# Will this change to a Trainium2 kernel pass its check?

The kernel runs 3 model parts in a row (unet, mamba780, pythia1b) on the 8 cores of one Trainium2 chip. It is written with Tile and Bass and kept as a source tree under src/, which a build step joins into one file. The check builds it, runs it in the instruction-level simulator with the race detector on, and compares the outputs with a reference. The source before the change passes.

## The change

~~~diff
--- a/src/common/arena.py
+++ b/src/common/arena.py
@@ -1,7 +1,7 @@
 from contextlib import contextmanager
 from src.common.kernel import BF, F32, P
 BASE, END = 16512, 229344
-SIZES = dict(CONST=8192, UW=33280, UG=23040, UA=19968, MO=9216, PK=49152, MA=27648, MW=28928, YT=7680, SPARE=5600)
+SIZES = dict(CONST=8192, UW=33280, UG=23040, UA=19968, MO=9216, PK=49152, MA=27648, MW=29568, YT=7680, SPARE=4960)
 START, _at = {}, BASE
 for _name, _size in SIZES.items():
     START[_name] = _at
--- /dev/null
+++ b/src/common/warm.py
@@ -0,0 +1,4 @@
+def warm(k, n, bank):
+    for _ in range(n):
+        k.pe.matmul(bank[:], k.sb["eye_bf"][:], k.sb["warm"][:])
+
--- a/src/mamba/config.py
+++ b/src/mamba/config.py
@@ -6,7 +6,7 @@
 CHUNKS = 10
 EXTRA = 4
 FOLD = ((0, 10, 128), (1, 11, 96), (8, 12, 16), (9, 13, 16))
-Z, U, BC, DT, WIDTH = 0, 384, 768, 1024, 1030
+Z, U, BC, DT, DT_END, WIDTH = 0, 384, 768, 1024, 1030, 1056
 EPS = 1e-5
 MASK = -(2.0**100)
 EIGHT = ("core_a", "core_b", "hbm")
--- a/src/mamba/prep.py
+++ b/src/mamba/prep.py
@@ -2,7 +2,7 @@
 from src.common.consts import repeat_table, second_table
 from src.common.kernel import ALU, BF
 from src.common.stream import RING, TURN, ring
-from src.mamba.config import FOLD, MASK
+from src.mamba.config import DT_END, FOLD, MASK
 from src.mamba.plan import L_BC, L_BCX, L_DT, L_DTX, L_U, L_UX, L_Z, L_ZX, vectors
 NVEC = 13
 def columns_begin(k):
@@ -56,11 +56,12 @@
     for i in (L_Z, L_ZX, L_U, L_UX, L_BC, L_BCX, L_DT, L_DTX):
         v.wait_ge(ring(k, i), TURN * (i // RING + 1))
     for ch in range(10):
-        v.tensor_scalar(s["win"][:, ch], s["win"][:, ch], s["gcol"][:, ch : ch + 1], None, ALU.mult).then_inc(k.sem("mp.w"), 1)
+        w = s["win"][:, ch, 0:DT_END]
+        v.tensor_scalar(w, w, s["gcol"][:, ch : ch + 1], None, ALU.mult).then_inc(k.sem("mp.w"), 1)
 def repeats(k):
     s, v = k.sb, k.dve
     v.wait_ge(k.sem("mp.w"), 10)
     for ch, x, rows in FOLD:
-        w = s["win"][0:rows, ch]
-        v.scalar_tensor_tensor(w, s["win"][0:rows, x], s["gcol"][0:rows, x : x + 1], w, ALU.mult, ALU.add).then_inc(k.sem("mp.w"), 1)
+        w = s["win"][0:rows, ch, 0:DT_END]
+        v.scalar_tensor_tensor(w, s["win"][0:rows, x, 0:DT_END], s["gcol"][0:rows, x : x + 1], w, ALU.mult, ALU.add).then_inc(k.sem("mp.w"), 1)
 
--- a/src/mamba/proj.py
+++ b/src/mamba/proj.py
@@ -1,5 +1,5 @@
 from src.common.exchange import arrival
-from src.mamba.config import CHUNKS, DT, MINE, WIDTH, Z
+from src.mamba.config import CHUNKS, DT, DT_END, MINE, Z
 from src.mamba.norm import GATHER
 def begin(k):
     for piece, value in (("A", 48), ("F", 96), ("B", 48)):
@@ -10,7 +10,7 @@
     s, pe = k.sb, k.pe
     for i in range(3):
         for ch in range(CHUNKS):
-            mm = pe.matmul(bank[:, 6 * i : 6 * i + 6], s["yT"][:, ch, 128 * i : 128 * i + 128], s["win"][:, ch, DT:WIDTH], start=(ch == 0), stop=(ch == 9))
+            mm = pe.matmul(bank[:, 6 * i : 6 * i + 6], s["yT"][:, ch, 128 * i : 128 * i + 128], s["win"][:, ch, DT:DT_END], start=(ch == 0), stop=(ch == 9))
     mm.then_inc(k.sem("mj.pe"), 1)
 def channels(k, bank, first):
     for ch in range(CHUNKS):
--- a/src/pythia/plan.py
+++ b/src/pythia/plan.py
@@ -8,7 +8,7 @@
 PLAN += pack("MA", 0, [("kp", (P, TOK, HEAD), BF)])
 PLAN += pack("UW", 0, [("wup", (P, CHUNKS, 128 * UP), BF)])
 PLAN += [("wdown", (P, UP, 2048), BF, "MW", 0), ("pwo", (P, 2, 2048), BF, "MW", 32768)]
-PLAN += pack("SPARE", 4352, [("prow", (NROWS, 128), BF), ("pcol", (P, NROWS), F32), ("rot", (64, 64), BF)])
+PLAN += pack("SPARE", 3712, [("prow", (NROWS, 128), BF), ("pcol", (P, NROWS), F32), ("rot", (64, 64), BF)])
 PLAN += pack("UA", 2560, [("xrow", (TOK, 128 * OWN), BF)])
 PLAN += pack("UA", 6400, [
     ("xh", (TOK, 128 * OWN), BF), ("xT", (P, CHUNKS, TOK), BF), ("ha", (P, CHUNKS, TOK), BF), ("hm", (P, CHUNKS, TOK), BF), ("pgain", (P, 4, CHUNKS, TOK), BF),
--- a/src/schedule.py
+++ b/src/schedule.py
@@ -1,6 +1,7 @@
 from src.common import arena, stream
 from src.common.exchange import PIECES, arrival, on_rank0_wait, sends_done
 from src.common.kernel import BF
+from src.common.warm import warm
 from src.common.tables import EXP, GELU, SILU, load_table
 from src.mamba import conv as m_conv, decay, gate, norm, output as m_output, plan as mamba, prep, proj, ssd
 from src.pythia import attention as p_attention, ffn, norm as p_norm, output as p_output, plan as pythia, prep as p_prep, qkv as p_qkv
@@ -17,24 +18,25 @@
     load.vectors(k)
     k.act.wait_ge(arrival(k, 0, "B"), 16)
     prep.dmas(k)
+    warm(k, 12, k.ps[7])
     conv.convolve1(k)
     after_gather(k, 0)
-    stream.issue(k, unet.L_C2, weights[unet.L_C2 : unet.EARLY])
-    stream.issue(k, pythia.L_KP, pythia.early(k))
+    stream.issue(k, unet.L_C2, weights[unet.L_C2 : unet.L_KS])
     conv.block2(k)
     prep.columns(k, k.ps[7])
     prep.diagonals(k)
     after_gather(k, 1)
-    stream.issue(k, unet.L_KS, weights[unet.EARLY :])
-    inputs = mamba.loads(k)
-    stream.issue(k, mamba.L_Z, inputs[0:2])
+    stream.issue(k, unet.L_KS, weights[unet.L_KS :])
+    stream.issue(k, pythia.L_KP, pythia.early(k))
+    warm(k, 12, k.ps[0])
     conv.convolve2(k)
     conv.block3(k)
     p_prep.dmas(k)
     after_gather(k, 2)
-    stream.issue(k, mamba.L_U, inputs[2:])
+    stream.issue(k, mamba.L_Z, mamba.loads(k))
     stream.issue(k, mamba.L_O, mamba.output_loads(k))
     stream.issue(k, pythia.L_K, pythia.resident(k, "k"))
+    warm(k, 14, k.ps[7])
     attention.run(k)
     conv.send(k, 3, "gB", 256)
     prep.gains(k)
@@ -42,67 +44,63 @@
     k.pe.wait_ge(k.sem("un.h"), 8)
     p_prep.columns(k, k.ps[5])
     p_prep.keys(k, (k.ps[0], k.ps[1]))
-    after_gather(k, 3)
-    stream.issue(k, pythia.L_Q, pythia.resident(k, "q"))
     output.project(k)
+    warm(k, 16, k.ps[7])
 def mamba_layer(k, y0):
     b = k.ps
     after_gather(k, 4)
-    stream.issue(k, pythia.L_V, pythia.resident(k, "vp"))
+    stream.issue(k, pythia.L_Q, pythia.resident(k, "qvp"))
     stream.issue(k, pythia.L_UP0, pythia.up(k, 0))
     stream.issue(k, pythia.L_UP1, pythia.up(k, 1))
     k.pe.wait_ge(k.sem("pk.ac"), 6)
     output.turn_rows(k)
     norm.squares(k)
     proj.begin(k)
-    got = output.send_rows(k, y0)
     proj.dt(k, b[0])
+    norm.sums(k, b[7])
     proj.channels(k, b[3], 384)
-    norm.sums(k, b[7])
-    for x in range(2):
-        proj.channels(k, b[1 + x], 768 + 128 * x)
+    proj.channels(k, b[1], 768)
+    decay.steps(k, b[0])
+    decay.cumulate(k, b[0])
+    decay.fades(k, 0, b[7])
+    proj.channels(k, b[2], 896)
+    decay.fades(k, 1, b[0])
     norm.spread(k, b[6])
-    decay.steps(k, b[0])
     m_conv.pad(k)
-    m_conv.scale(k, 2)
-    decay.cumulate(k, b[0])
-    for x in range(2):
+    for x in (2, 0, 1):
         m_conv.scale(k, x)
-    for m in (1, 2):
-        proj.channels(k, b[3 + m], 384 + 128 * m)
-    decay.fades(k, 0, b[7])
+    proj.channels(k, b[4], 512)
+    decay.fades(k, 2, b[7])
+    proj.channels(k, b[5], 640)
+    decay.fades(k, 3, b[0])
+    for x in (3, 4):
+        m_conv.scale(k, x)
+    m_conv.taps(k, 0)
+    decay.fades(k, 4, b[7])
+    m_conv.taps(k, 1)
     proj.gate(k, b[6], 2, "mn.dv", 2)
     gate.copy_z(k, 2, b[6])
-    for x in (3, 4):
-        m_conv.scale(k, x)
-    decay.fades(k, 1, b[0])
-    m_conv.taps(k, 0)
-    m_conv.taps(k, 1)
-    proj.gate(k, b[6], 1, "mg.z", 1)
-    decay.fades(k, 2, b[7])
-    gate.copy_z(k, 1, b[6])
-    m_conv.taps(k, 2)
-    decay.fades(k, 3, b[0])
-    proj.gate(k, b[6], 0, "mg.z", 2)
-    gate.copy_z(k, 0, b[6])
-    decay.fades(k, 4, b[7])
-    m_conv.taps(k, 3)
-    m_conv.taps(k, 4)
+    got = output.send_rows(k, y0)
+    for x in (2, 3, 4):
+        m_conv.taps(k, x)
     load_table(k, SILU)
     for x in range(5):
         m_conv.activate(k, x)
+    ssd.link(k, b[7])
+    proj.gate(k, b[6], 1, "mg.z", 1)
+    gate.copy_z(k, 1, b[6])
+    ssd.turn(k)
+    ssd.values(k)
     k.pe.wait_ge(k.sem("mf.ac"), 16)
     m_output.residual24(k, b[0])
-    k.pe.wait_ge(k.sem("mg.z"), 3)
-    m_output.residual(k, b[6])
+    proj.gate(k, b[6], 0, "mg.z", 2)
+    gate.copy_z(k, 0, b[6])
+    m_output.residual(k, b[3])
     k.sp.wait_ge(k.sem("mo.xp"), 1)
     k.sp.wait_ge(k.sem("mj.pe"), 9)
-    weights = pythia.last(k)
-    stream.issue(k, pythia.L_PO, weights[0:2])
-    ssd.link(k, b[7])
-    ssd.turn(k)
-    ssd.values(k)
+    stream.issue(k, pythia.L_PO, pythia.last(k)[0:2])
     gate.silu(k, 2)
+    k.pe.wait_ge(k.sem("mo.dv24"), 1)
     ssd.states(k, b[7], b[0])
     for c in (1, 0):
         gate.silu(k, c)
--- a/src/unet/load.py
+++ b/src/unet/load.py
@@ -34,6 +34,7 @@
     v.memset(s["ones_bf"][:], 1.0)
     v.memset(s["inv64"][:], 1.0 / 64)
     v.memset(s["neghalf"][:], -0.5)
+    v.memset(s["warm"][:], 0.0)
     v.memset(s["vec"][:, ZERO, :], 0.0)
     for g in ("gA", "gB"):
         v.memset(s[g][:, :, COL - 1 : COL], 0.0)
--- a/src/unet/plan.py
+++ b/src/unet/plan.py
@@ -48,12 +48,13 @@
     ("rec0", (P, 512), F32, "UA", 14944),
     ("rec1", (P, 128), F32, "UA", 16992),
     ("inv64", (P, 128), BF, "CONST", 3072),
+    ("warm", (P, 512), BF, "MA", 26496),
     ("neghalf", (P, 128), F32, "CONST", 3456),
     ("pt", (P, 2, 4, 512), BF, "UG", 0),
     ("ptc", (P, 4, 512), BF, "MA", 12288),
     ("yT", (P, CHUNKS, 384), BF, "YT", 0),
 ]
-L_C1, L_C2, L_Q, L_QS, L_K, EARLY, L_KS, L_V, L_VS, L_O = 0, 3, 6, 7, 8, 9, 10, 11, 12, 13
+L_C1, L_C2, L_Q, L_QS, L_K, L_KS, L_V, L_VS, L_O, EARLY = 0, 3, 6, 7, 8, 9, 10, 11, 12, 13
 LOADS = 14
 def _rows(dst, src):
     by = src.rearrange("(r q) n -> r q n", q=160)
~~~

## Review

The change moves loads, adds warm matmuls, widens WIDTH to 1056 and reorders the Mamba layer. The question for src/schedule.py lines 1 to 80 is what order stands around each changed line.

~~~text
$ cat -n src/schedule.py | sed -n '1,80p'
1	from src.common import arena, stream
2	from src.common.exchange import PIECES, arrival, on_rank0_wait, sends_done
3	from src.common.kernel import BF
4	from src.common.tables import EXP, GELU, SILU, load_table
5	from src.mamba import conv as m_conv, decay, gate, norm, output as m_output, plan as mamba, prep, proj, ssd
6	from src.pythia import attention as p_attention, ffn, norm as p_norm, output as p_output, plan as pythia, prep as p_prep, qkv as p_qkv
7	from src.unet import attention, conv, load, output, plan as unet
8	def after_gather(k, n):
9	    k.sp.wait_ge(arrival(k, n, "B"), 16 * (n // 2 + 1))
10	def unet_layer(k):
11	    load.dmas(k)
12	    weights = unet.loads(k)
13	    stream.issue(k, 0, weights[0 : unet.L_C2])
14	    load.turn(k)
15	    prep.columns_begin(k)
16	    conv.block1(k)
17	    load.vectors(k)
18	    k.act.wait_ge(arrival(k, 0, "B"), 16)
19	    prep.dmas(k)
20	    conv.convolve1(k)
21	    after_gather(k, 0)
22	    stream.issue(k, unet.L_C2, weights[unet.L_C2 : unet.EARLY])
23	    stream.issue(k, pythia.L_KP, pythia.early(k))
24	    conv.block2(k)
25	    prep.columns(k, k.ps[7])
26	    prep.diagonals(k)
27	    after_gather(k, 1)
28	    stream.issue(k, unet.L_KS, weights[unet.EARLY :])
29	    inputs = mamba.loads(k)
30	    stream.issue(k, mamba.L_Z, inputs[0:2])
31	    conv.convolve2(k)
32	    conv.block3(k)
33	    p_prep.dmas(k)
34	    after_gather(k, 2)
35	    stream.issue(k, mamba.L_U, inputs[2:])
36	    stream.issue(k, mamba.L_O, mamba.output_loads(k))
37	    stream.issue(k, pythia.L_K, pythia.resident(k, "k"))
38	    attention.run(k)
39	    conv.send(k, 3, "gB", 256)
40	    prep.gains(k)
41	    prep.repeats(k)
42	    k.pe.wait_ge(k.sem("un.h"), 8)
43	    p_prep.columns(k, k.ps[5])
44	    p_prep.keys(k, (k.ps[0], k.ps[1]))
45	    after_gather(k, 3)
46	    stream.issue(k, pythia.L_Q, pythia.resident(k, "q"))
47	    output.project(k)
48	def mamba_layer(k, y0):
49	    b = k.ps
50	    after_gather(k, 4)
51	    stream.issue(k, pythia.L_V, pythia.resident(k, "vp"))
52	    stream.issue(k, pythia.L_UP0, pythia.up(k, 0))
53	    stream.issue(k, pythia.L_UP1, pythia.up(k, 1))
54	    k.pe.wait_ge(k.sem("pk.ac"), 6)
55	    output.turn_rows(k)
56	    norm.squares(k)
57	    proj.begin(k)
58	    got = output.send_rows(k, y0)
59	    proj.dt(k, b[0])
60	    proj.channels(k, b[3], 384)
61	    norm.sums(k, b[7])
62	    for x in range(2):
63	        proj.channels(k, b[1 + x], 768 + 128 * x)
64	    norm.spread(k, b[6])
65	    decay.steps(k, b[0])
66	    m_conv.pad(k)
67	    m_conv.scale(k, 2)
68	    decay.cumulate(k, b[0])
69	    for x in range(2):
70	        m_conv.scale(k, x)
71	    for m in (1, 2):
72	        proj.channels(k, b[3 + m], 384 + 128 * m)
73	    decay.fades(k, 0, b[7])
74	    proj.gate(k, b[6], 2, "mn.dv", 2)
75	    gate.copy_z(k, 2, b[6])
76	    for x in (3, 4):
77	        m_conv.scale(k, x)
78	    decay.fades(k, 1, b[0])
79	    m_conv.taps(k, 0)
80	    m_conv.taps(k, 1)
~~~

In src/schedule.py after_gather(k, 3) stands before output.project at lines 45 to 47, and the change removes it. The question for lines 80 to 159 is what follows the reordered Mamba calls.

~~~text
$ cat -n src/schedule.py | sed -n '80,159p'
80	    m_conv.taps(k, 1)
81	    proj.gate(k, b[6], 1, "mg.z", 1)
82	    decay.fades(k, 2, b[7])
83	    gate.copy_z(k, 1, b[6])
84	    m_conv.taps(k, 2)
85	    decay.fades(k, 3, b[0])
86	    proj.gate(k, b[6], 0, "mg.z", 2)
87	    gate.copy_z(k, 0, b[6])
88	    decay.fades(k, 4, b[7])
89	    m_conv.taps(k, 3)
90	    m_conv.taps(k, 4)
91	    load_table(k, SILU)
92	    for x in range(5):
93	        m_conv.activate(k, x)
94	    k.pe.wait_ge(k.sem("mf.ac"), 16)
95	    m_output.residual24(k, b[0])
96	    k.pe.wait_ge(k.sem("mg.z"), 3)
97	    m_output.residual(k, b[6])
98	    k.sp.wait_ge(k.sem("mo.xp"), 1)
99	    k.sp.wait_ge(k.sem("mj.pe"), 9)
100	    weights = pythia.last(k)
101	    stream.issue(k, pythia.L_PO, weights[0:2])
102	    ssd.link(k, b[7])
103	    ssd.turn(k)
104	    ssd.values(k)
105	    gate.silu(k, 2)
106	    ssd.states(k, b[7], b[0])
107	    for c in (1, 0):
108	        gate.silu(k, c)
109	    ssd.inside(k, 2, b[4])
110	    ssd.carried(k, 2, b[7])
111	    gate.gate(k, 2, b[4])
112	    ssd.inside(k, 1, b[5])
113	    ssd.carried_pe(k, 1, b[0])
114	    ssd.inside(k, 0, b[3])
115	    gate.turn(k, 2, b[6])
116	    ssd.carried_dve(k, 1, b[0])
117	    on_rank0_wait(k, "un.rows", got)
118	    gate.send24(k)
119	    for c, bank, out in ((1, b[5], b[1]), (0, b[3], b[2])):
120	        gate.gate(k, c, bank)
121	        gate.turn(k, c, out)
122	    k.pe.wait_ge(k.sem("mg.out"), 1)
123	    m_output.last24(k, b[4])
124	    p_prep.gains(k)
125	    k.sp.wait_ge(k.sem("un.own"), 16)
126	    m_output.hand_over(k)
127	def pythia_layer(k, y1):
128	    b = k.ps
129	    load_table(k, EXP)
130	    k.pool.wait_ge(k.sem("mo.r"), 32)
131	    gate.send(k)
132	    k.sp.wait_ge(k.sem("mg.r"), 32)
133	    stream.issue(k, pythia.L_DN1, pythia.last(k)[2:])
134	    p_output.begin(k)
135	    p_norm.statistics(k)
136	    p_norm.turn(k, "xh", b[3], "pn.dv", 7)
137	    p_norm.affine(k, 0, "ha", b[3])
138	    p_norm.affine(k, 1, "hm", b[3])
139	    for i, bank in enumerate((b[1], b[2], b[6])):
140	        p_qkv.project(k, i, bank)
141	    p_qkv.finish(k, (b[1], b[2], b[6]), b[0])
142	    p_attention.scores(k, b[4], b[5])
143	    p_attention.softmax(k, b[5])
144	    ffn.up(k, b[7], range(0, 4))
145	    p_attention.turn(k, b[0], b[3])
146	    p_attention.mix(k, b[1])
147	    ffn.up(k, b[7], range(4, 8))
148	    load_table(k, GELU)
149	    ffn.gelu(k, b[7])
150	    p_norm.turn(k, "xrow", b[4], "mo.r", 32)
151	    p_norm.residual(k, b[4])
152	    m_output.project(k, 2, b[5])
153	    p_output.partial(k, b[6])
154	    for c in (2, 1, 0):
155	        m_output.block_scale(k, c)
156	    p_output.send(k, b[6])
157	    p_output.reduce_dve(k)
158	    m_output.project(k, 1, b[2])
159	    p_output.rows(k, b[0])
~~~

This one asks where src/unet/plan.py places the U-Net tiles, and which loads it lists.

~~~text
$ cat -n src/unet/plan.py | sed -n '1,80p'
1	from concourse import bass
2	from src.common.kernel import BF, F32, P
3	from src.unet.config import CHUNKS, MINE, PITCH
4	PLAN = [
5	    ("eye", (P, 128), F32, "CONST", 0),
6	    ("groups", (P, 512), BF, "CONST", 512),
7	    ("groups_f", (P, 512), F32, "UA", 14944),
8	    ("eye_bf", (P, 128), BF, "CONST", 2560),
9	    ("ones_bf", (P, 128), BF, "CONST", 2816),
10	    ("wc1", (P, CHUNKS, 3, MINE), BF, "UW", 0),
11	    ("wc2", (P, CHUNKS, 3, MINE), BF, "UW", 9600),
12	    ("wq", (P, CHUNKS, 192), BF, "UW", 19200),
13	    ("wk", (P, CHUNKS, 192), BF, "UW", 23040),
14	    ("wv", (P, CHUNKS, MINE), BF, "UW", 26880),
15	    ("wo", (P, CHUNKS, MINE), BF, "UW", 30080),
16	    ("gA", (P, CHUNKS, PITCH), BF, "UG", 0),
17	    ("gB", (P, CHUNKS, PITCH), BF, "UG", 11520),
18	    ("xt", (P, 4, MINE), BF, "UA", 0),
19	    ("x0", (P, 512), BF, "UA", 1280),
20	    ("x1", (P, 128), BF, "UA", 2304),
21	    ("xn0", (P, 512), F32, "UA", 2560),
22	    ("xn1", (P, 128), F32, "UA", 4608),
23	    ("h0", (P, 512), BF, "UA", 5120),
24	    ("h1", (P, 128), BF, "UA", 6144),
25	    ("vrow", (16, MINE), BF, "UA", 6400),
26	    ("vrow4", (16, 128), BF, "UA", 6720),
27	    ("vec", (P, 11, 2), F32, "UA", 6976),
28	    ("gn_st", (P, 12), F32, "UA", 7072),
29	    ("gn_mv", (P, 4), F32, "UA", 7136),
30	    ("gn_gm", (P, 4), F32, "UA", 7168),
31	    ("gn_hi", (P, 4), BF, "CONST", 1536),
32	    ("gn_lo", (P, 4), BF, "CONST", 1568),
33	    ("gn_ms", (P, 2), F32, "CONST", 1600),
34	    ("gn_sc", (P, 2), F32, "UA", 7200),
35	    ("gn_bi", (P, 2), F32, "UA", 7232),
36	    ("brow", (4, 128), BF, "UA", 7264),
37	    ("brv", (1, MINE), BF, "UA", 7520),
38	    ("bcol", (P, 4), F32, "UA", 7840),
39	    ("bvb", (P, MINE), F32, "UA", 7872),
40	    ("q0", (P, 512), BF, "UA", 8512),
41	    ("k0", (P, 512), BF, "UA", 9536),
42	    ("qs", (P, 256), BF, "UA", 10560),
43	    ("ks", (P, 512), BF, "UA", 11072),
44	    ("v0", (P, 4, MINE), BF, "UA", 12096),
45	    ("negm", (P, 3, 4), BF, "UA", 13376),
46	    ("mrow", (P, 512), BF, "UA", 13408),
47	    ("mrowc", (P, 256), BF, "UA", 14432),
48	    ("rec0", (P, 512), F32, "UA", 14944),
49	    ("rec1", (P, 128), F32, "UA", 16992),
50	    ("inv64", (P, 128), BF, "CONST", 3072),
51	    ("neghalf", (P, 128), F32, "CONST", 3456),
52	    ("pt", (P, 2, 4, 512), BF, "UG", 0),
53	    ("ptc", (P, 4, 512), BF, "MA", 12288),
54	    ("yT", (P, CHUNKS, 384), BF, "YT", 0),
55	]
56	L_C1, L_C2, L_Q, L_QS, L_K, EARLY, L_KS, L_V, L_VS, L_O = 0, 3, 6, 7, 8, 9, 10, 11, 12, 13
57	LOADS = 14
58	def _rows(dst, src):
59	    by = src.rearrange("(r q) n -> r q n", q=160)
60	    return [(dst[:, 0:8], src.rearrange("(r q) n -> q r n", q=160)[0:128])] + [(dst[:, 8 + h], by[:, 128 + h : 160 : 2]) for h in range(2)]
61	def loads(k):
62	    s, w = k.sb, {x: k.ins[f"unet_w_{x}"] for x in ("c1", "c2", "q", "k", "v", "o")}
63	    odd = k.rank(k.sp) % 2
64	    out = [_rows(s[f"w{c}"][:, :, j], w[c][j]) for c in ("c1", "c2") for j in range(3)]
65	    for x in "qk":
66	        out.append(_rows(s[f"w{x}"][:, :, 0:128], w[x][:, bass.ds(odd * 192, 128)]))
67	        out.append(_rows(s[f"w{x}"][:, :, 128:192], w[x][:, 128:192]))
68	    out.append(_rows(s["wv"][:, :, 0:128], w["v"][:, bass.ds(odd * 192, 128)]))
69	    out.append(_rows(s["wv"][:, :, 128:160], w["v"][:, bass.ds(odd * 32 + 128, 32)]))
70	    by = w["o"].rearrange("(k q) n -> q k n", q=320)
71	    last = w["o"].rearrange("(k q) n -> k q n", q=320)[:, 128:192].rearrange("k (x h) n -> k x (h n)", h=2)
72	    wo = s["wo"]
73	    out.append([(wo[:, 0:8:2], by[0:128]), (wo[:, 1:8:2], by[192:320]), (wo[:, 8:10].rearrange("p h n -> p (h n)"), last)])
74	    assert len(out) == LOADS - 1
75	    return out
~~~

src/unet/plan.py line 56 numbers the loads, with EARLY 9 and L_KS 10 before the change, and line 52 and 53 place pt and ptc. This one asks what src/mamba/plan.py places in MW and MA, and which loads it numbers.

~~~text
$ cat -n src/mamba/plan.py | sed -n '1,80p'
1	from concourse import bass
2	from src.common.arena import pack
3	from src.common.kernel import BF, F32, P
4	from src.mamba.config import BC, CHUNKS, DT, EXTRA, MINE, OUT, OUT_A, OUT_B, U, WIDTH, Z
5	from src.unet.plan import LOADS as UNET_LOADS
6	KC = CHUNKS + EXTRA
7	PLAN = pack("CONST", 4096, [("tri", (P, 128), F32), ("ones_f", (P, 128), F32), ("mask4", (P, 512), BF), ("mask_f", (P, 512), F32)])
8	PLAN += pack("MW", 0, [("win", (P, KC, WIDTH), BF)])
9	PLAN += pack("CONST", 1632, [("tri_bf", (P, 128), BF), ("dah", (P, 18), BF), ("dal", (P, 18), BF), ("gT24", (P, 3, 24), BF)])
10	PLAN += pack("MO", 0, [("wom", (P, 24, OUT), BF)])
11	PLAN += pack("UG", 0, [("G", (P, 24, 384), BF)])
12	PLAN += pack("UA", 6400, [
13	    ("E", (P, 18, 128), BF), ("vald", (P, 3, MINE), BF), ("vald2", (P, 2, MINE), BF), ("S1", (P, MINE), BF), ("S2", (P, MINE), BF),
14	    ("ysum", (P, 2, MINE), F32)])
15	PLAN += pack("UA", 19456, [("wcol", (P, 10), BF), ("sel", (P, 4, OUT_B), BF)])
16	PLAN += pack("UG", 18432, [
17	    ("link", (P, 384), BF), ("put2", (P, 2, 128), BF), ("y1a", (P, 3, OUT_A), BF), ("y1b", (P, 3, OUT_B), BF), ("xb", (P, 3, OUT_B), BF),
18	    ("G24", (P, 24, 24), BF), ("ssg24", (24, 8), F32), ("y24", (24, OUT), BF), ("x24", (24, OUT), BF)])
19	PLAN += pack("MA", 0, [("sq", (P, CHUNKS, 384), BF)])
20	PLAN += pack("MA", 0, [("sz", (P, 3, MINE), BF), ("mg", (P, 3, MINE), BF), ("gT", (P, 3, 384), BF), ("sqj", (P, MINE), BF)])
21	PLAN += pack("MA", 7680, [("Rb", (P, 384), F32), ("uS", (P, 5, 392), BF), ("valT", (P, 3, 384), BF), ("putT", (P, 384), BF), ("getT", (P, 384), BF)])
22	PLAN += pack("MA", 16992, [
23	    ("dg", (P, 20, 128), BF), ("dskip", (P, 3, 128), BF), ("mvrow", (17, 128), BF), ("trow", (4, 640), BF), ("brow3", (1, 18), BF),
24	    ("gcol", (P, 17), F32), ("tapc", (P, 20), F32), ("b18", (P, 18), F32), ("skc", (P, 3), F32), ("rst", (P, 3), F32),
25	    ("dx", (P, 18), F32), ("dl", (P, 18), F32), ("dt", (P, 18), F32), ("da", (P, 18), F32), ("na", (P, 6), F32), ("nrl", (P, 18), F32),
26	    ("tot", (P, 18), F32), ("er", (P, 18), F32), ("de", (P, 18), F32), ("et", (P, 18), F32), ("ssq", (P, 3), F32),
27	    ("ssg", (P, 8, 3), F32), ("rs", (P, 3), F32), ("rs24", (24, 1), F32), ("selx", (P, 4, OUT_B), F32)])
28	FIRST = UNET_LOADS
29	L_Z, L_ZX, L_U, L_UX, L_BC, L_BCX, L_DT, L_DTX, L_O = range(FIRST, FIRST + 9)
30	LOADS = FIRST + 9
31	def _rows(dst, src):
32	    by = src.rearrange("(r q) n -> r q n", q=160)
33	    return [(dst[:, 0:8], src.rearrange("(r q) n -> q r n", q=160)[0:128])] + [(dst[:, 8 + h], by[:, 128 + h : 160 : 2]) for h in range(2)]
34	def _extra(dst, src):
35	    last = src[1408:1440].rearrange("(c h) n -> c h n", h=2)
36	    return [(dst[:, 10], src[1280:1408]), (dst[0:96, 11], src[1440:1536]), (dst[0:16, 12:14], last)]
37	def loads(k):
38	    win, w = k.sb["win"], {x: k.ins[f"mamba780_w_{x}"] for x in ("z", "u", "dt")}
39	    mine = w["u"][:, bass.ds(k.rank(k.sp) * MINE, MINE)]
40	    out = []
41	    for at, n, src in ((Z, MINE, w["z"]), (U, MINE, mine), (BC, 256, w["u"][:, 3072:3328]), (DT, 6, w["dt"])):
42	        out += [_rows(win[:, :, at : at + n], src[0:1280]), _extra(win[:, :, at : at + n], src)]
43	    return out
44	def output_loads(k):
45	    w, rank = k.sb["wom"], k.rank(k.sp)
46	    by = k.ins["mamba780_w_o"].rearrange("(k p) n -> p k n", p=128)
47	    a, b = by[:, :, bass.ds(rank * OUT_A, OUT_A)], by[:, :, bass.ds(rank * OUT_B + 1280, OUT_B)]
48	    return [[(w[:, 0:12, 0:OUT_A], a[:, 0:12]), (w[:, 12:24, 0:OUT_A], a[:, 12:24]), (w[:, :, OUT_A:OUT], b)]]
49	def vectors(k):
50	    s, ins = k.sb, {x: k.ins[f"mamba780_{x}"] for x in ("g_a", "taps", "dt_bias", "a_log", "skip", "g_o")}
51	    g, r = ins["g_a"], s["mvrow"]
52	    by = g[0:1280].rearrange("(r q) -> r q", q=160)
53	    out = [(r[0:8, :], by[:, 0:128], False)]
54	    out += [(r[8 + h : 9 + h, :].rearrange("o (r c) -> o r c", r=8), by[:, 128 + h : 160 : 2].unsqueeze(0), True) for h in range(2)]
55	    out += [(r[10:11, :], g[1280:1408].unsqueeze(0), False), (r[11:12, 0:96], g[1440:1536].unsqueeze(0), False)]
56	    out += [(r[12 + h : 13 + h, 0:16], g[1408 + h : 1440 : 2].unsqueeze(0), True) for h in range(2)]
57	    out += [(r[14:17, :], ins["g_o"].rearrange("(m p) -> m p", p=128), False)]
58	    mine = ins["taps"][:, bass.ds(k.rank(k.act) * MINE, MINE)]
59	    out += [(s["trow"][:, 0:384], mine, False), (s["trow"][:, 384:640], ins["taps"][:, 3072:3328], False)]
60	    return out + [(s["brow3"][:, 6 * i : 6 * i + 6], ins[x].unsqueeze(0), False) for i, x in enumerate(("dt_bias", "a_log", "skip"))]
~~~

This one asks what src/pythia/plan.py places, which loads it numbers, and whether the name qvp is understood by resident.

~~~text
$ cat -n src/pythia/plan.py | sed -n '1,80p'
1	from src.common.arena import pack
2	from src.common.kernel import BF, F32, P
3	from src.mamba.plan import LOADS as MAMBA_LOADS
4	from src.unet.plan import EARLY
5	from src.pythia.config import CHUNKS, HEAD, NROWS, OWN, TOK, UP
6	PLAN = pack("PK", 0, [("kT", (P, 2, TOK, 128), BF), ("pwq", (P, CHUNKS, HEAD), BF), ("pwk", (P, CHUNKS, HEAD), BF), ("pwv", (P, CHUNKS, HEAD), BF),
7	                      ("vp", (P, TOK, HEAD), BF)])
8	PLAN += pack("MA", 0, [("kp", (P, TOK, HEAD), BF)])
9	PLAN += pack("UW", 0, [("wup", (P, CHUNKS, 128 * UP), BF)])
10	PLAN += [("wdown", (P, UP, 2048), BF, "MW", 0), ("pwo", (P, 2, 2048), BF, "MW", 32768)]
11	PLAN += pack("SPARE", 4352, [("prow", (NROWS, 128), BF), ("pcol", (P, NROWS), F32), ("rot", (64, 64), BF)])
12	PLAN += pack("UA", 2560, [("xrow", (TOK, 128 * OWN), BF)])
13	PLAN += pack("UA", 6400, [
14	    ("xh", (TOK, 128 * OWN), BF), ("xT", (P, CHUNKS, TOK), BF), ("ha", (P, CHUNKS, TOK), BF), ("hm", (P, CHUNKS, TOK), BF), ("pgain", (P, 4, CHUNKS, TOK), BF),
15	    ("pt1", (P, CHUNKS, TOK), BF), ("qk", (P, 2, 2, TOK), BF), ("vT", (P, 2, TOK), F32), ("prod", (P, 2, TOK), F32), ("sS", (P, TOK), F32),
16	    ("pe1", (TOK, 130), BF), ("pT", (P, TOK), BF), ("dg2", (TOK, 2, TOK), F32), ("rp", (P, 2, TOK), F32), ("mixT", (P, 2, TOK), BF),
17	    ("upb", (P, UP, TOK), F32), ("hid", (P, UP, TOK), BF), ("eye8", (P, 128), BF)])
18	PLAN += pack("MA", 7680, [("rv", (P, 8, 2 * TOK), F32), ("y2row", (TOK, 2048), BF), ("po", (P, CHUNKS, TOK), F32), ("ysl", (P, 2, TOK), F32),
19	                          ("y2s", (TOK, HEAD), BF), ("lnst", (TOK, 24), F32), ("lnmv", (TOK, 2), F32), ("lnr", (TOK, 1), F32), ("smx", (TOK, 4), F32)])
20	L_KP = EARLY
21	L_K, L_Q, L_V, L_VP, L_UP0, L_UP1, L_PO, L_DN0, L_DN1 = range(MAMBA_LOADS, MAMBA_LOADS + 9)
22	def _thirds(dst, src, cuts):
23	    return [(dst[:, a:b], src[:, a:b]) for a, b in zip(cuts, cuts[1:])]
24	def _rows(x):
25	    return x.rearrange("(k p) n -> p k n", p=128)
26	def early(k):
27	    past = k.ins["pythia1b_k_past"].rearrange("b o s e -> s (b o) e")
28	    return [_thirds(k.sb["kp"], past, (0, 8, 16, 24))]
29	def resident(k, names):
30	    past = k.ins["pythia1b_v_past"].rearrange("b o s e -> s (b o) e")
31	    return [_thirds(k.sb["vp"], past, (0, 8, 16, 24)) if x == "p" else _thirds(k.sb[f"pw{x}"], _rows(k.ins[f"pythia1b_w_{x}"]), (0, 6, 11, 16)) for x in names]
32	def up(k, half):
33	    cuts = (0, 3, 6, 8) if half == 0 else (8, 11, 14, 16)
34	    return [_thirds(k.sb["wup"], _rows(k.ins["pythia1b_w_up"]), cuts)]
35	def last(k):
36	    o, dn = _rows(k.ins["pythia1b_w_o"]), _rows(k.ins["pythia1b_w_down"])
37	    w = k.sb["pwo"]
38	    out = [[(w[:, 0], o[:, 0]), (w[:, 1, 0:1024], o[:, 1, 0:1024]), (w[:, 1, 1024:2048], o[:, 1, 1024:2048])]]
39	    return out + [_thirds(k.sb["wdown"], dn, cuts) for cuts in ((0, 2, 3, 4), (4, 6, 7, 8))]
~~~

This one asks how src/common/arena.py computes the regions.

~~~text
$ cat -n src/common/arena.py | sed -n '1,70p'
1	from contextlib import contextmanager
2	from src.common.kernel import BF, F32, P
3	BASE, END = 16512, 229344
4	SIZES = dict(CONST=8192, UW=33280, UG=23040, UA=19968, MO=9216, PK=49152, MA=27648, MW=28928, YT=7680, SPARE=5600)
5	START, _at = {}, BASE
6	for _name, _size in SIZES.items():
7	    START[_name] = _at
8	    _at += _size
9	assert _at <= END, _at
10	def pack(region, byte, tensors):
11	    rows = []
12	    for name, shape, dtype in tensors:
13	        size = 2 if dtype == BF else 4
14	        for n in shape[1:]:
15	            size *= n
16	        rows.append((name, shape, dtype, region, byte))
17	        byte += (size + 31) // 32 * 32
18	    assert byte <= SIZES[region], (region, name, byte)
19	    return rows
20	def place(k, plan):
21	    for name, shape, dtype, region, byte in plan:
22	        k.sb[name] = k.nc.alloc_sbuf_tensor_at(name, list(shape), dtype, offset=START[region] + byte)
23	def banks(k):
24	    for i in range(8):
25	        k.ps[i] = k.nc.alloc_psum_tensor(f"bank{i}", [P, 512], F32)
26	@contextmanager
27	def section(k, name, dram=()):
28	    k.sb.touched, k.ps.touched, done = frozenset(), frozenset(), {}
29	    with k.tc.tile_critical(name=name, done=done):
30	        yield
31	        fins = {k.sem(f"{name}.{e}"): eng for e, eng in (("pe", k.pe), ("act", k.act), ("dve", k.dve), ("pool", k.pool), ("sp", k.sp))}
32	        tiles = [t[:] for t in (*(k.sb[n] for n in sorted(k.sb.touched)), *(k.ps[i] for i in sorted(k.ps.touched)), *dram)]
33	        for fin, eng in fins.items():
34	            eng.nop().then_inc(fin, 1)
35	            done[(fin, 1)] = tiles
~~~

pwo at MW byte 32768 still ends where SPARE byte 3712 begins. This one asks for the waits and increments of src/mamba/decay.py, whose calls move on banks 0 and 7.

~~~text
$ cat -n src/mamba/decay.py | sed -n '1,80p'
1	from src.common.kernel import ACT, ALU
2	def blocks(ap):
3	    return ap.rearrange("p (c h) -> p c h", c=3)
4	def steps(k, bank):
5	    s, v, a, dv, ac = k.sb, k.dve, k.act, k.sem("md.dv"), k.sem("md.ac")
6	    a.wait_ge(k.sem("mp.dv"), 5)
7	    a.activation(s["na"][:], s["b18"][:, 6:12], ACT.Exp).then_inc(ac, 1)
8	    v.wait_ge(k.sem("mj.pe"), 1)
9	    v.wait_ge(k.sem("mn.pool"), 1)
10	    v.tensor_tensor(blocks(s["dx"][:]), blocks(bank[:, 0:18]), s["rst"][:].unsqueeze(2).to_broadcast([128, 3, 6]), ALU.mult).then_inc(dv, 1)
11	    v.wait_ge(dv, 1)
12	    v.tensor_tensor(blocks(s["dx"][:]), blocks(s["dx"][:]), s["b18"][:, 0:6].unsqueeze(1).to_broadcast([128, 3, 6]), ALU.add).then_inc(dv, 1)
13	    a.wait_ge(dv, 2)
14	    a.activation(s["dl"][:], s["dx"][:], ACT.Abs).then_inc(ac, 1)
15	    a.wait_ge(ac, 2)
16	    a.activation(s["dl"][:], s["dl"][:], ACT.Exp, scale=-1.0).then_inc(ac, 1)
17	    a.wait_ge(ac, 3)
18	    a.activation(s["dl"][:], s["dl"][:], ACT.Ln, bias=1.0).then_inc(ac, 1)
19	    v.wait_ge(ac, 4)
20	    v.scalar_tensor_tensor(s["dt"][:], s["dx"][:], 0.0, s["dl"][:], ALU.max, ALU.add).then_inc(dv, 1)
21	    v.wait_ge(dv, 3)
22	    na = s["na"][:].unsqueeze(1).to_broadcast([128, 3, 6])
23	    v.scalar_tensor_tensor(blocks(s["da"][:]), blocks(s["dt"][:]), -1.0, na, ALU.mult, ALU.mult).then_inc(dv, 1)
24	    v.wait_ge(dv, 4)
25	    v.tensor_copy(s["dah"][:], s["da"][:]).then_inc(dv, 1)
26	    v.wait_ge(dv, 5)
27	    v.tensor_tensor(s["dal"][:], s["da"][:], s["dah"][:], ALU.subtract).then_inc(dv, 1)
28	def cumulate(k, bank):
29	    s, pe, v, a, dv, ac = k.sb, k.pe, k.dve, k.act, k.sem("md.dv"), k.sem("md.ac")
30	    pe.wait_ge(dv, 4)
31	    pe.matmul(bank[:, 0:18], s["tri"][:], s["da"][:])
32	    pe.matmul(bank[:, 18:36], s["ones_f"][:], s["da"][:]).then_inc(k.sem("md.pe"), 1)
33	    v.wait_ge(k.sem("md.pe"), 1)
34	    v.tensor_scalar(s["nrl"][:], bank[:, 0:18], -1.0, None, ALU.mult).then_inc(dv, 1)
35	    v.tensor_copy(s["tot"][:], bank[:, 18:36]).then_inc(dv, 1)
36	    v.wait_ge(dv, 8)
37	    v.tensor_tensor(s["de"][:], s["tot"][:], s["nrl"][:], ALU.add).then_inc(dv, 1)
38	    a.wait_ge(dv, 9)
39	    a.activation(s["er"][:], s["nrl"][:], ACT.Exp, scale=-1.0).then_inc(ac, 1)
40	    a.activation(s["de"][:], s["de"][:], ACT.Exp).then_inc(ac, 1)
41	    a.activation(s["et"][:], s["tot"][:], ACT.Exp).then_inc(ac, 1)
42	def fades(k, g, bank):
43	    s, pe, a, fp, fa = k.sb, k.pe, k.act, k.sem("mf.pe"), k.sem("mf.ac")
44	    n = 4 if g < 4 else 2
45	    if g == 0:
46	        pe.wait_ge(k.sem("md.dv"), 9)
47	    elif g >= 2:
48	        pe.wait_ge(fa, 4 * (g - 1))
49	    pe.matmul(bank[:, 0 : 128 * n], s["eye_bf"][:], s["mask4"][:, 0 : 128 * n], start=True, stop=False)
50	    for i in range(n):
51	        q = 4 * g + i
52	        for term in ("dah", "dal"):
53	            mm = pe.matmul(bank[:, 128 * i : 128 * i + 128], s[term][:, q : q + 1].to_broadcast([128, 128]), s["tri_bf"][:], start=False,
54	                           stop=(i == n - 1 and term == "dal"))
55	    mm.then_inc(fp, 1)
56	    a.wait_ge(fp, g + 1)
57	    for i in range(n):
58	        q = 4 * g + i
59	        a.activation(s["E"][:, q], bank[:, 128 * i : 128 * i + 128], ACT.Exp, bias=s["nrl"][:, q : q + 1]).then_inc(fa, 1)
~~~

This one asks what src/mamba/proj.py waits for and increments in dt, channels and gate.

~~~text
$ cat -n src/mamba/proj.py | sed -n '1,60p'
1	from src.common.exchange import arrival
2	from src.mamba.config import CHUNKS, DT, MINE, WIDTH, Z
3	from src.mamba.norm import GATHER
4	def begin(k):
5	    for piece, value in (("A", 48), ("F", 96), ("B", 48)):
6	        k.pe.wait_ge(arrival(k, GATHER, piece), value)
7	    k.pe.wait_ge(k.sem("mp.w"), 14)
8	    k.pe.wait_ge(k.sem("un.y"), 4)
9	def dt(k, bank):
10	    s, pe = k.sb, k.pe
11	    for i in range(3):
12	        for ch in range(CHUNKS):
13	            mm = pe.matmul(bank[:, 6 * i : 6 * i + 6], s["yT"][:, ch, 128 * i : 128 * i + 128], s["win"][:, ch, DT:WIDTH], start=(ch == 0), stop=(ch == 9))
14	    mm.then_inc(k.sem("mj.pe"), 1)
15	def channels(k, bank, first):
16	    for ch in range(CHUNKS):
17	        mm = k.pe.matmul(bank[:, 0:384], k.sb["win"][:, ch, first : first + 128], k.sb["yT"][:, ch], start=(ch == 0), stop=(ch == 9))
18	    mm.then_inc(k.sem("mj.pe"), 1)
19	def gate(k, bank, i, sem, value):
20	    k.pe.wait_ge(k.sem(sem), value)
21	    for ch in range(CHUNKS):
22	        mm = k.pe.matmul(bank[:, 0:384], k.sb["yT"][:, ch, 128 * i : 128 * i + 128], k.sb["win"][:, ch, Z : Z + MINE], start=(ch == 0), stop=(ch == 9))
23	    mm.then_inc(k.sem("mj.pe"), 1)
~~~

This one asks what src/mamba/conv.py waits for and increments in pad, scale, taps and activate.

~~~text
$ cat -n src/mamba/conv.py | sed -n '1,70p'
1	from src.common.kernel import ACT, ALU
2	TAPS = (3, 4, 0, 1, 2)
3	LEFT = 8
4	PLACE = (1, 2, 0, 3, 4)
5	def pad(k):
6	    k.dve.memset(k.sb["uS"][:, :, 0:LEFT], 0.0).then_inc(k.sem("mc.dv"), 1)
7	def scale(k, x):
8	    v = k.dve
9	    v.wait_ge(k.sem("mn.dv"), 2)
10	    v.wait_ge(k.sem("mj.pe"), 2 + PLACE[x])
11	    v.tensor_tensor(k.sb["uS"][:, x, LEFT : LEFT + 384], k.ps[1 + x][:, 0:384], k.sb["Rb"][:], ALU.mult).then_inc(k.sem("mc.dv"), 1)
12	def taps(k, x):
13	    pe, s = k.pe, k.sb
14	    pe.wait_ge(k.sem("mc.dv"), 2 + PLACE[x])
15	    for j in range(4):
16	        at = LEFT - 3 + j
17	        mm = pe.matmul(k.ps[1 + x][:, 0:384], s["dg"][:, 4 * TAPS[x] + j], s["uS"][:, x, at : at + 384], start=(j == 0), stop=(j == 3))
18	    mm.then_inc(k.sem("mc.pe"), 1)
19	def activate(k, x):
20	    a, s = k.act, k.sb
21	    out = s["putT"][:] if x == 0 else s["getT"][:] if x == 1 else s["valT"][:, x - 2]
22	    a.wait_ge(k.sem("mc.pe"), 1 + x)
23	    a.activation(out, k.ps[1 + x][:, 0:384], ACT.Silu).then_inc(k.sem("mc.ac"), 1)
~~~

On the Mamba lines, in the new order mj.pe still counts 2, 3, 4, 5, 6 for banks 3, 1, 2, 4, 5. This one asks what src/mamba/gate.py waits for in copy_z, silu, gate and turn.

~~~text
$ cat -n src/mamba/gate.py | sed -n '1,80p'
1	from src.common.kernel import ACT, ALU, BF
2	from src.mamba.config import MINE
3	def copy_z(k, c, bank):
4	    k.act.wait_ge(k.sem("mj.pe"), 9 - c)
5	    k.act.wait_ge(k.sem("mn.pool"), 1)
6	    k.act.activation(k.sb["sz"][:, c], bank[:, 0:MINE], ACT.Identity, scale=k.sb["rst"][:, c : c + 1]).then_inc(k.sem("mg.z"), 1)
7	def silu(k, c):
8	    k.act.wait_ge(k.sem("mg.z"), 3 - c)
9	    k.act.activation(k.sb["sz"][:, c], k.sb["sz"][:, c], ACT.Silu).then_inc(k.sem("mg.ac"), 1)
10	def gate(k, c, bank):
11	    s, v, a = k.sb, k.dve, k.act
12	    v.wait_ge(k.sem("ms.pe"), 10 - 2 * c)
13	    v.wait_ge(k.sem("mg.ac"), 3 - c)
14	    y = bank[:, 0:MINE]
15	    if c:
16	        v.wait_ge(k.sem("ms.dv"), 14 - c)
17	        v.tensor_tensor(s["ysum"][:, c - 1], y, s["ysum"][:, c - 1], ALU.add).then_inc(k.sem("mg.dv"), 1)
18	        v.wait_ge(k.sem("mg.dv"), 3 - c)
19	        y = s["ysum"][:, c - 1]
20	    v.tensor_tensor(s["mg"][:, c], y, s["sz"][:, c], ALU.mult).then_inc(k.sem("mg.out"), 1)
21	    a.wait_ge(k.sem("mg.out"), 3 - c)
22	    if c < 2:
23	        a.wait_ge(k.sem("mg.sq"), 2 - c)
24	    a.activation(s["sqj"][:], s["mg"][:, c], ACT.Square, accum_out=s["ssq"][:, c : c + 1]).then_inc(k.sem("mg.sq"), 1)
25	def turn(k, c, bank):
26	    s, pe, v, n = k.sb, k.pe, k.dve, 3 - c
27	    b = bank[:].bitcast(BF)
28	    pe.wait_ge(k.sem("mg.out"), n)
29	    for m in range(3):
30	        mm = pe.transpose(b[:, 128 * m : 128 * m + 128], s["mg"][:, c, 128 * m : 128 * m + 128], s["eye_bf"][:])
31	    mm.then_inc(k.sem("mg.pe"), 1)
32	    v.wait_ge(k.sem("mg.pe"), n)
33	    src = b[:, 0:384].rearrange("p (m t) -> p m t", m=3)
34	    gain = s["gcol"][:, 14:17].unsqueeze(2)
35	    if c == 2:
36	        v.tensor_tensor(s["gT24"][:], src[:, :, 104:128], gain.to_broadcast([128, 3, 24]), ALU.mult).then_inc(k.sem("mg.t"), 1)
37	    v.tensor_tensor(s["gT"][:, :, 128 * c : 128 * c + 128], src, gain.to_broadcast([128, 3, 128]), ALU.mult).then_inc(k.sem("mg.t"), 1)
38	def send24(k):
39	    s, p = k.sb, k.pool
40	    how = dict(remote_sem=k.sem("mg.r24"), local_sem=k.sem("mg.l"))
41	    p.wait_ge(k.sem("mg.sq"), 1)
42	    p.remote_dma_broadcast_einops(s["ssg24"][:].unsqueeze(2), s["ssq"][104:128, 2:3], repeat="R p i -> S p R i", **how)
43	    p.wait_ge(k.sem("mg.t"), 1)
44	    dst = s["G24"][:].rearrange("p (r m) t -> p r (m t)", r=8)
45	    p.remote_dma_broadcast_einops(dst, s["gT24"][:].rearrange("p m t -> p (m t)"), repeat="R p f -> S p R f", **how)
46	def send(k):
47	    s, p = k.sb, k.pool
48	    how = dict(remote_sem=k.sem("mg.r"), local_sem=k.sem("mg.l"))
49	    p.wait_ge(k.sem("mg.t"), 4)
50	    p.wait_ge(k.sem("mg.sq"), 3)
51	    p.remote_dma_broadcast_einops(s["ssg"][:], s["ssq"][:], repeat="R p i -> S p R i", **how)
52	    p.remote_dma_broadcast_einops(s["G"][:], s["gT"][:], repeat="R p m t -> S p (R m) t", **how)
~~~

This one asks what src/mamba/output.py waits for in residual24 and residual.

~~~text
$ cat -n src/mamba/output.py | sed -n '1,80p'
1	from src.common.exchange import to_rank0
2	from src.common.kernel import ALU, AXIS, BF
3	from src.common.stream import RING, TURN, ring
4	from src.mamba.config import EPS, INNER, OUT, OUT_A, OUT_B
5	from src.mamba.plan import L_O
6	PICK = (0, 1, 8, 9)
7	def residual(k, bank):
8	    s, pe = k.sb, k.pe
9	    for c in range(3):
10	        for i, ch in enumerate(PICK):
11	            mm = pe.matmul(bank[:, OUT_B * c : OUT_B * c + OUT_B], s["yT"][:, ch, 128 * c : 128 * c + 128], s["sel"][:, i], start=(i == 0), stop=(i == 3))
12	    mm.then_inc(k.sem("mo.xp"), 1)
13	    k.dve.wait_ge(k.sem("mo.xp"), 1)
14	    k.dve.tensor_copy(s["xb"][:].rearrange("p c n -> p (c n)"), bank[:, 0 : 3 * OUT_B]).then_inc(k.sem("mo.x"), 1)
15	def residual24(k, bank):
16	    s, pe, b, eye = k.sb, k.pe, bank[:].bitcast(BF), k.sb["eye_bf"]
17	    pe.transpose(b[0:24, 0:128], s["x0"][:, 360:384], eye[:])
18	    pe.transpose(b[0:24, 128:160], s["x1"][64:96, 104:128], eye[64:96, 64:96])
19	    for i, ch in enumerate(PICK):
20	        mm = pe.matmul(bank[0:24, 128 : 128 + OUT_B], s["yT"][:, ch, 360:384], s["sel"][:, i], start=(i == 0), stop=(i == 3))
21	    mm.then_inc(k.sem("mo.pe24"), 1)
22	    v = k.dve
23	    v.wait_ge(k.sem("mo.pe24"), 1)
24	    v.tensor_copy(s["x24"][:, 0:OUT_A], b[0:24, 0:OUT_A])
25	    v.tensor_copy(s["x24"][:, OUT_A:OUT], bank[0:24, 128 : 128 + OUT_B]).then_inc(k.sem("mo.dv24"), 1)
26	def scale(k, out, sums, dv, value, pool):
27	    v = k.dve
28	    v.tensor_reduce(out, sums, AXIS.X, ALU.add).then_inc(dv, 1)
29	    v.wait_ge(dv, value - 1)
30	    v.tensor_scalar(out, out, 1.0 / INNER, EPS, ALU.mult, ALU.add).then_inc(dv, 1)
31	    k.pool.wait_ge(dv, value)
32	    k.pool.tensor_tensor(out, out, k.sb["neghalf"][0 : out.shape[0], 0:1], ALU.pow).then_inc(pool, 1)
33	def last24(k, bank):
34	    s, pe, v = k.sb, k.pe, k.dve
35	    pe.wait_ge(ring(k, L_O), TURN * (L_O // RING + 1))
36	    pe.wait_ge(k.sem("mg.r24"), 32)
37	    for kk in range(24):
38	        mm = pe.matmul(bank[0:24, 0:OUT], s["G24"][:, kk], s["wom"][:, kk], start=(kk == 0), stop=(kk == 23))
39	    mm.then_inc(k.sem("mo.pe24"), 1)
40	    v.wait_ge(k.sem("mg.r24"), 32)
41	    scale(k, s["rs24"][:], s["ssg24"][:], k.sem("mo.dv24"), 3, k.sem("mo.pool24"))
42	    v.wait_ge(k.sem("mo.pool24"), 1)
43	    v.wait_ge(k.sem("mo.pe24"), 2)
44	    v.scalar_tensor_tensor(s["y24"][:], bank[0:24, 0:OUT], s["rs24"][:], s["x24"][:], ALU.mult, ALU.add).then_inc(k.sem("mo.dv24"), 1)
45	def hand_over(k):
46	    p, x, y = k.pool, k.sb["xrow"], k.sb["y24"]
47	    p.wait_ge(k.sem("mo.dv24"), 4)
48	    how = dict(remote_sem=k.sem("mo.r"), local_sem=k.sem("mg.l"), repeat="R p c -> S p (R c)")
49	    p.remote_dma_broadcast_einops(x[:, 0 : 8 * OUT_A], y[:, 0:OUT_A], **how)
50	    p.remote_dma_broadcast_einops(x[:, 8 * OUT_A :], y[:, OUT_A:OUT], **how)
51	def block_scale(k, c):
52	    k.dve.wait_ge(k.sem("mg.r"), 32)
53	    scale(k, k.sb["rs"][:, c : c + 1], k.sb["ssg"][:, :, c], k.sem("mo.dv"), 6 - 2 * c, k.sem("mo.pool"))
54	def project(k, c, bank):
55	    s, pe = k.sb, k.pe
56	    pe.wait_ge(k.sem("mg.r"), 32)
57	    for kk in range(24):
58	        mm = pe.matmul(bank[:, 0:OUT], s["G"][:, kk, 128 * c : 128 * c + 128], s["wom"][:, kk], start=(kk == 0), stop=(kk == 23))
59	    mm.then_inc(k.sem("mo.pe"), 1)
60	def evacuate(k, c, bank):
61	    s, v, n = k.sb, k.dve, 3 - c
62	    rs = s["rs"][:, c : c + 1]
63	    v.wait_ge(k.sem("mo.x"), 1)
64	    v.wait_ge(k.sem("mo.pool"), n)
65	    v.wait_ge(k.sem("mo.pe"), n)
66	    v.scalar_tensor_tensor(s["y1a"][:, c], bank[:, 0:OUT_A], rs, s["xt"][:, c], ALU.mult, ALU.add)
67	    v.scalar_tensor_tensor(s["y1b"][:, c], bank[:, OUT_A:OUT], rs, s["xb"][:, c], ALU.mult, ALU.add).then_inc(k.sem("mo.y"), 1)
68	def rows(k, dram):
69	    a, b = k.sb["y1a"][:], k.sb["y1b"][:]
70	    out = dram.rearrange("(i p) c -> p i c", p=128)
71	    first = 8 * OUT_A
72	    def moves(r):
73	        return [(out[:, :, OUT_A * r : OUT_A * r + OUT_A], a), (out[:, :, first + OUT_B * r : first + OUT_B * r + OUT_B], b)]
74	    k.pool.wait_ge(k.sem("mo.y"), 3)
75	    k.sp.wait_ge(k.sem("mo.y"), 3)
76	    for dst, src in moves(0):
77	        k.sp.dma_start(out=dst, in_=src).then_inc(k.sem("mo.own"), 16)
78	    return to_rank0(k, moves, "mo.rows")
~~~

This one asks what src/mamba/ssd.py waits for in link, turn, values and states.

~~~text
$ cat -n src/mamba/ssd.py | sed -n '1,80p'
1	from src.common.kernel import ALU, BF
2	from src.mamba.config import HEAD, HEADS, MINE
3	def heads(ap):
4	    return ap.rearrange("p (h e) -> p h e", h=HEADS)
5	def over(col, c, n):
6	    return col[:, HEADS * c : HEADS * c + HEADS].unsqueeze(2).to_broadcast([128, HEADS, n])
7	def link(k, bank):
8	    s, pe, a, v = k.sb, k.pe, k.act, k.dve
9	    pe.wait_ge(k.sem("mc.ac"), 2)
10	    for c in range(3):
11	        t = slice(128 * c, 128 * c + 128)
12	        mm = pe.matmul(bank[:, t], s["putT"][:, t], s["getT"][:, t])
13	    mm.then_inc(k.sem("ms.pe"), 1)
14	    a.wait_ge(k.sem("ms.pe"), 1)
15	    a.copy(s["link"][:], bank[:, 0:384]).then_inc(k.sem("ms.ac"), 1)
16	    v.wait_ge(k.sem("ms.ac"), 1)
17	    for c in range(3):
18	        v.wait_ge(k.sem("mf.ac"), 6 * c + 6)
19	        e = s["E"][:, 6 * c : 6 * c + 6]
20	        v.tensor_tensor(e, e, s["link"][:, 128 * c : 128 * c + 128].unsqueeze(1).to_broadcast([128, HEADS, 128]), ALU.mult).then_inc(k.sem("ms.dv"), 1)
21	def turn(k):
22	    s, pe, sp = k.sb, k.pe, k.sem("ms.pe")
23	    b4, b5, eye = k.ps[4][:].bitcast(BF), k.ps[5][:].bitcast(BF), s["eye_bf"]
24	    pe.wait_ge(k.sem("mc.ac"), 5)
25	    for c in range(3):
26	        for m in range(3):
27	            dst = (b4[:, 512 * c : 512 * c + 384] if c < 2 else b5[:, 0:384])[:, 128 * m : 128 * m + 128]
28	            mm = pe.transpose(dst, s["valT"][:, m, 128 * c : 128 * c + 128], eye[:])
29	        if c == 1:
30	            mm.then_inc(sp, 1)
31	    for c in range(2):
32	        mm = pe.transpose(b5[:, 512 + 128 * c : 640 + 128 * c], s["putT"][:, 128 * c : 128 * c + 128], eye[:])
33	    mm.then_inc(sp, 1)
34	def values(k):
35	    s, v, a, sp, dv = k.sb, k.dve, k.act, k.sem("ms.pe"), k.sem("ms.dv")
36	    b4, b5 = k.ps[4][:].bitcast(BF), k.ps[5][:].bitcast(BF)
37	    a.wait_ge(sp, 3)
38	    a.copy(s["put2"][:].rearrange("p c n -> p (c n)"), b5[:, 512:768]).then_inc(k.sem("ms.ac"), 1)
39	    v.wait_ge(sp, 2)
40	    for c in range(2):
41	        v.tensor_tensor(heads(s["vald"][:, c]), heads(b4[:, 512 * c : 512 * c + 384]), over(s["dt"], c, HEAD), ALU.mult).then_inc(dv, 1)
42	    v.wait_ge(k.sem("md.ac"), 7)
43	    for c in range(2):
44	        v.wait_ge(dv, 4 + c)
45	        v.tensor_tensor(heads(s["vald2"][:, c]), heads(s["vald"][:, c]), over(s["de"], c, HEAD), ALU.mult).then_inc(dv, 1)
46	    v.wait_ge(k.sem("ms.ac"), 2)
47	    v.tensor_tensor(heads(s["vald"][:, 2]), heads(b5[:, 0:384]), over(s["dt"], 2, HEAD), ALU.mult).then_inc(dv, 1)
48	def states(k, bank1, bank2):
49	    s, pe, v, sp, dv = k.sb, k.pe, k.dve, k.sem("ms.pe"), k.sem("ms.dv")
50	    pe.wait_ge(dv, 7)
51	    pe.wait_ge(k.sem("ms.ac"), 2)
52	    for c, bank in enumerate((bank1, bank2)):
53	        pe.matmul(bank[:, 0:MINE], s["put2"][:, c], s["vald2"][:, c]).then_inc(sp, 1)
54	    v.wait_ge(sp, 4)
55	    v.tensor_copy(s["S1"][:], bank1[:, 0:MINE]).then_inc(dv, 1)
56	    v.tensor_tensor(heads(s["Rb"][:]), heads(bank1[:, 0:MINE]), over(s["et"], 1, HEAD), ALU.mult).then_inc(dv, 1)
57	    v.wait_ge(sp, 5)
58	    v.wait_ge(dv, 10)
59	    v.tensor_tensor(s["S2"][:], s["Rb"][:], bank2[:, 0:MINE], ALU.add).then_inc(dv, 1)
60	def inside(k, c, bank):
61	    s, pe = k.sb, k.pe
62	    pe.wait_ge(k.sem("ms.dv"), 8)
63	    for m in range(3):
64	        pe.matmul(bank[:, 128 * m : 128 * m + 128], s["valT"][:, m, 128 * c : 128 * c + 128], s["dskip"][:, m], start=(m == 0), stop=False, skip_group_check=True)
65	    for h in range(HEADS):
66	        mm = pe.matmul(bank[:, HEAD * h : HEAD * h + HEAD], s["E"][:, 6 * c + h], s["vald"][:, c, HEAD * h : HEAD * h + HEAD],
67	                       start=False, stop=(h == HEADS - 1), skip_group_check=True)
68	    mm.then_inc(k.sem("ms.pe"), 1)
69	def carried_pe(k, c, bank):
70	    k.pe.wait_ge(k.sem("ms.dv"), 11)
71	    k.pe.matmul(bank[:, 0:MINE], k.sb["getT"][:, 128 * c : 128 * c + 128], k.sb["S2" if c == 2 else "S1"][:]).then_inc(k.sem("ms.pe"), 1)
72	def carried_dve(k, c, bank):
73	    k.dve.wait_ge(k.sem("ms.pe"), 11 - 2 * c)
74	    k.dve.tensor_tensor(heads(k.sb["ysum"][:, c - 1]), heads(bank[:, 0:MINE]), over(k.sb["er"], c, HEAD), ALU.mult).then_inc(k.sem("ms.dv"), 1)
75	def carried(k, c, bank):
76	    carried_pe(k, c, bank)
77	    carried_dve(k, c, bank)
~~~

No hazard examined was found to fire, and the question for the check is whether the changed kernel passes.

## Verdict

1. Memory: win takes 14 * 1056 * 2 = 29568 bytes, exactly MW. 29568 + 7680 + 3712 = 40960 = 32768 + 8192, so pwo ends where prow starts. PO and DN0 still wait for mo.xp 1 and mj.pe 9. warm at MA 26496 lies behind the mamba pack and ends at 27520, inside 27648. Padding columns 1030 to 1055 are not read, as prep and proj stop at DT_END.
2. Loads: unet numbers close up to 12, kp takes 13. Issue order still rises, and resident "qvp" fills 24 to 26.
3. Mamba counts: mj.pe 2 to 6 still match banks 3, 1, 2, 4, 5; mc.dv matches PLACE. Fades wait for md.dv 9 and mf.ac 4, 8, 12. Link on bank 7 follows mc.ac 2, behind the last fade on ACT.
4. Greatest risk, moved residuals: bank 0 is guarded by the new mo.dv24 1 wait. Bank 3 is written after mc.ac 5; its DVE copy precedes ms.dv 11, which PE awaits before inside 0. Bank 6 is reused after mg.out 1, behind mg.ac 1, which follows copy_z 0 on ACT. No cycle found.

Forecast: passes.

## The check

~~~text
tile_stack_unet_mamba780_pythia1b.py: 35 modules, 1702 lines
Relative error of output 0 in the simulator: 2.764e-03
Relative error of output 1 in the simulator: 4.613e-03
Relative error of output 2 in the simulator: 5.408e-03
1 passed
~~~

## What the pass rests on

The check answered that the changed kernel passes, with relative errors up to 5.408e-03. The question now is whether the new PE wait for mo.dv24 in src/schedule.py alone orders the DVE reads of bank 0 before ssd.states overwrites it.

The PE wait for mo.dv24 1 before ssd.states guards bank 0. In residual24 DVE copies x24 out of bank 0, now behind ssd.values on DVE. ssd.states writes bank 0 from PE after ms.dv 7 and ms.ac 2, and ms.dv 7 and 8 are raised before those copies. Without the wait, no line read orders the two copies before the PE matmul into bank 0, so the race detector should report a write after read on bank 0.

~~~diff
--- a/src/schedule.py
+++ b/src/schedule.py
@@ -100,7 +100,6 @@
     k.sp.wait_ge(k.sem("mj.pe"), 9)
     stream.issue(k, pythia.L_PO, pythia.last(k)[0:2])
     gate.silu(k, 2)
-    k.pe.wait_ge(k.sem("mo.dv24"), 1)
     ssd.states(k, b[7], b[0])
     for c in (1, 0):
         gate.silu(k, c)
~~~

Data race: the race detector should raise RaceCondition on bank 0, between the DVE copy into x24 at src/mamba/output.py line 24 or 25 and the PE matmul at src/mamba/ssd.py line 53.

~~~text
tile_stack_unet_mamba780_pythia1b.py: 35 modules, 1701 lines
E   concourse.bass_interp.WorkerRaceCondition: Worker process crashed during simulation: 1 (exit code 1), 2 (exit code 1), 3 (exit code 1), 4 (exit code 1), 5 (exit code 1), 6 (exit code 1), 7 (exit code 1), 8 (exit code 1)
E   Worker 1 raised bass_rust.PsumBankConflict: PSUM bank conflict (core 0): DVE READ(bank0) and the earlier PE WRITE(bank0) both use PSUM bank 0, partitions 0-31, and nothing orders them: the earlier instruction is PE instruction #1011 and engine DVE is only synchronized with PE instructions through #987. Two engines may not access one 2048-byte PSUM bank within the same 32-partition quadrant at the same time, reads included and whether or not their bytes overlap (here partitions 0-127 on PE and 0-23 on DVE): the bank is one single-ported RAM per partition and the hardware does not arbitrate. On trn2 the NEFF runs to completion and NRT reports TRAINIUM_NC_ERROR_TYPE_PSUM_COLLISION (NRT_EXEC_COMPLETED_WITH_ERR, code 1004), a colliding read can return corrupted data and a colliding Activation or DVE write is mostly dropped; measured for every pairing of a PE write, an Activation read or write and a DVE read or write in one block, clean across quadrants and across banks. Order the two with a semaphore wait, or put them on different banks. (neuron-cc's scheduler fences such pairs, in a 
E   Prior Instruction I-2310 :  PE Matmult out=[dt.float32@bank0_set:[[512, 128], [1, 384]]] in=[dt.bfloat16@timed_kernel/vald2_158_set+384:[[768, 128], [1, 384]], dt.bfloat16@timed_kernel/put2_165_set+128:[[256, 128], [1, 128]]] start_tensor_calc=True stop_tensor_calc=True tile_size=(128, 128) tile_position=(0, 0)  update:S[ms_pe]++1 layer=timed_kernel
E   Current Instruction I-2265 : DVE TensorCopy wait:S[mo_pe24]>=1 out=[dt.bfloat16@timed_kernel/x24_172_set:[[192, 24], [1, 160]]] in=[dt.bfloat16@bank0_set:[[1024, 24], [1, 160]]]  layer=timed_kernel
E   Prior WRITE AP: PhysicalAccessPattern(ap=[[512, 128], [1, 384]], offset=0, dtype=dt.float32, dynamic_ap_info=None, memref='bank0', memsetref='bank0_set', shape_register=None, bass_ap=None)
E   Current READ AP: PhysicalAccessPattern(ap=[[1024, 24], [1, 160]], offset=0, dtype=dt.bfloat16, dynamic_ap_info=None, memref='bank0', memsetref='bank0_set', shape_register=None, bass_ap=None)
E   Prior Instruction Traceback:
E     File "test_sim_stack_unet_mamba780_pythia1b.py", line 1161, in test_tile_stack_unet_mamba780_pythia1b
E       _rtest()
E     File "test_sim_stack_unet_mamba780_pythia1b.py", line 867, in test_tile_stack_unet_mamba780_pythia1b
E       _ret = tile_stack_unet_mamba780_pythia1b_kernel(tc, ins, outs)
E     File "src/main.py:9, in tile_stack_unet_mamba780_pythia1b_kernel
E       schedule__run(common_kernel__Kernel(tc, ins, outs))
E     File "src/schedule.py:176, in schedule__run
E       schedule__mamba_layer(k, y0)
E     File "src/schedule.py:103, in schedule__mamba_layer
E       mamba_ssd__states(k, b[7], b[0])
E     File "src/mamba/ssd.py:53, in mamba_ssd__states
E       pe.matmul(bank[:, 0:mamba_config__MINE], s["put2"][:, c], s["vald2"][:, c]).then_inc(sp, 1)
E   Current Instruction Traceback:
E     File "test_sim_stack_unet_mamba780_pythia1b.py", line 1161, in test_tile_stack_unet_mamba780_pythia1b
E       _rtest()
E     File "test_sim_stack_unet_mamba780_pythia1b.py", line 867, in test_tile_stack_unet_mamba780_pythia1b
E       _ret = tile_stack_unet_mamba780_pythia1b_kernel(tc, ins, outs)
E     File "src/main.py:9, in tile_stack_unet_mamba780_pythia1b_kernel
E       schedule__run(common_kernel__Kernel(tc, ins, outs))
E     File "src/schedule.py:176, in schedule__run
E       schedule__mamba_layer(k, y0)
E     File "src/schedule.py:95, in schedule__mamba_layer
E       mamba_output__residual24(k, b[0])
E     File "src/mamba/output.py:24, in mamba_output__residual24
E       v.tensor_copy(s["x24"][:, 0:mamba_config__OUT_A], b[0:24, 0:mamba_config__OUT_A])
E   (The other workers' errors are in this exception's `raised`, and on stderr.)
1 failed
~~~

## Why

In src/schedule.py the change moves residual24 behind ssd.values, so the DVE copies of bank 0 into x24 come after the increments of ms.dv to 7 and 8. The wait in ssd.states for ms.dv 7 no longer covers them; the new PE wait for mo.dv24 1 does. The changed kernel passed. Without that wait alone it failed: worker 1 raised PsumBankConflict on bank 0, between the PE matmul of src/mamba/ssd.py line 53 and the DVE copy of src/mamba/output.py line 24. The runs do not isolate the moves on banks 3 and 6, the warm matmuls or the load order.

Bank 0 held where PE, before its ssd.states matmul into that bank, awaited a DVE increment at or behind the x24 copies, and failed where the DVE increments it awaited there all came before them.

Read before the verdict: src/schedule.py:1-80, src/schedule.py:80-159, src/unet/plan.py:1-80, src/mamba/plan.py:1-80, src/pythia/plan.py:1-80, src/common/arena.py:1-70, src/mamba/decay.py:1-80, src/mamba/proj.py:1-60, src/mamba/conv.py:1-70, src/mamba/gate.py:1-80, src/mamba/output.py:1-80, src/mamba/ssd.py:1-80.
